# Will this change to a Trainium2 kernel pass its check?

The kernel runs 3 model parts in a row (lintf, moonenc, read2) on the 8 cores of one Trainium2 chip. It is written with Tile and Bass and kept as a source tree under src/, which a build step joins into one file. The check builds it, runs it in the instruction-level simulator with the race detector on, and compares the outputs with a reference. The source before the change passes.

## The change

~~~diff
--- a/src/moonenc/attend.py
+++ b/src/moonenc/attend.py
@@ -95,6 +95,7 @@
             out_of_psum(K, l, i)
         if i:
             values(K, l, i - 1)
+        spin(1)
     values(K, l, C.TILES - 1)
     divided(K, l)
     K.act.preload_act_table(AF.Gelu_apprx_tanh)
--- a/src/read2/config.py
+++ b/src/read2/config.py
@@ -6,8 +6,8 @@
 _WINDOWS = (
     ((5, "act"), (6, "dve"), (5, "act"), (6, "dve")),
     ((5, "act"), (7, "act"), (6, "act")), ((5, "act"), (7, "dve"), (6, "dve"), (5, "act"), (7, "dve")), ((5, "act"), (7, "act"), (6, "act")),
-    ((5, "act"), (7, "act"), (6, "act"), (5, "dve"), (7, "dve"), (6, "dve")), ((6, "act"), (7, "dve")),
-    ((6, "act"), (7, "dve"), (6, "act"), (7, "dve"), (6, "act"), (7, "dve"), (6, "act")),
+    ((5, "act"), (7, "act"), (6, "act"), (4, "dve"), (5, "act"), (7, "dve"), (6, "act"), (4, "dve"), (5, "dve"), (7, "act")),
+    ((6, "act"), (7, "dve")), ((6, "act"), (7, "dve"), (6, "dve")),
 )
 FILL = sum(_WINDOWS, ())
 _ENDS = [sum(map(len, _WINDOWS[: n + 1])) for n in range(len(_WINDOWS))]
--- a/src/read2/program.py
+++ b/src/read2/program.py
@@ -7,15 +7,16 @@
     K.dve.wait_ge(K.mm.dvC, 18)
     mlp.enter(K)
     fill.window(K, WINDOWS[4])
-    spin(8)
+    spin(1)
     mlp.hidden(K)
+    spin(4)
     mlp.partial(K)
     fill.window(K, WINDOWS[5])
     mlp.residual(K)
     spin(2)
     mlp.total(K)
     fill.window(K, WINDOWS[6])
-    spin(4)
+    spin(2)
 def leave(K):
     readout.run(K)
     combine.mixer(K)
~~~

## Review

The diff rewrites the window list in src/read2/config.py and, in src/read2/program.py, lowers two spin counts and adds a spin(4); src/moonenc/attend.py gains a spin(1). What do the rest of config.py's lines define, and what do the pairs such as (4, "dve") mean there?

~~~text
$ cat -n src/read2/config.py | sed -n '1,60p'
1	D, WIDE, EXTRA, HID, OWN, EPS = 576, 416, 160, 192, 16, 1e-6
2	KB, KP = 6, 96
3	GROUPS, TILES = 6, 8
4	HALF = 288
5	SLOT = (1, 2, 3, 0, 4, 5)
6	_WINDOWS = (
7	    ((5, "act"), (6, "dve"), (5, "act"), (6, "dve")),
8	    ((5, "act"), (7, "act"), (6, "act")), ((5, "act"), (7, "dve"), (6, "dve"), (5, "act"), (7, "dve")), ((5, "act"), (7, "act"), (6, "act")),
9	    ((5, "act"), (7, "act"), (6, "act"), (5, "dve"), (7, "dve"), (6, "dve")), ((6, "act"), (7, "dve")),
10	    ((6, "act"), (7, "dve"), (6, "act"), (7, "dve"), (6, "act"), (7, "dve"), (6, "act")),
11	)
12	FILL = sum(_WINDOWS, ())
13	_ENDS = [sum(map(len, _WINDOWS[: n + 1])) for n in range(len(_WINDOWS))]
14	WINDOWS = [range(end - len(w), end) for w, end in zip(_WINDOWS, _ENDS)]
~~~

config.py lines 6-14 showed FILL as the flattened pairs and WINDOWS as index ranges over it; the pairs' meaning is not stated there. The diff puts a first number 4 into window 4, which lines 7-10 did not contain. Where are FILL, WINDOWS and fill.window used, and where is spin defined and called?

~~~text
$ grep -rnE '\bFILL\b|\bWINDOWS\b|fill\.window|def spin|spin\(|def window' src
src/schedule.py:17:from src.read2.config import FILL
src/schedule.py:65:        fill.wait_all(K, K.pool, len(FILL))
src/common/warm.py:2:def spin(pe, ident, bank, count):
src/moonenc/mlp.py:20:    warm.spin(pe, K.c.ident, banks.bank(K.pairs, 6), 2)
src/moonenc/mlp.py:34:    warm.spin(pe, K.c.ident, banks.bank(K.pairs, 6), 2)
src/moonenc/attend.py:79:    def spin(count):
src/moonenc/attend.py:80:        warm.spin(K.pe, K.c.ident, banks.bank(K.pairs, 7), count)
src/moonenc/attend.py:85:    spin(3)
src/moonenc/program.py:7:from src.read2.config import WINDOWS
src/moonenc/program.py:15:    def spin(bank, count):
src/moonenc/program.py:16:        warm.spin(K.pe, K.c.ident, banks.bank(K.pairs, bank), count)
src/moonenc/program.py:22:    fill.wait_all(K, K.pe, WINDOWS[0].stop)
src/moonenc/program.py:28:            spin(4, 2)
src/moonenc/program.py:30:            fill.window(K, WINDOWS[1])
src/moonenc/program.py:31:            spin(4, 4)
src/moonenc/program.py:33:        spin(4, 2)
src/moonenc/program.py:38:            spin(0, 6)
src/moonenc/program.py:42:            fill.window(K, WINDOWS[2])
src/moonenc/program.py:43:            spin(0, 6)
src/moonenc/program.py:44:            fill.wait_all(K, K.pe, WINDOWS[2].stop)
src/moonenc/program.py:48:            spin(0, 3)
src/moonenc/program.py:49:            mlp.merge(K, l, lambda: (late.window(K, LC.LATE_WINDOWS[3]), spin(0, 6)))
src/moonenc/program.py:54:            spin(0, 3)
src/moonenc/program.py:55:            mlp.merge(K, l, lambda: (fill.window(K, WINDOWS[3]), spin(0, 5), K.pe.wait_ge(K.lm.y, 3)))
src/moonenc/program.py:56:            fill.wait_all(K, K.pe, WINDOWS[3].stop)
src/read2/config.py:12:FILL = sum(_WINDOWS, ())
src/read2/config.py:14:WINDOWS = [range(end - len(w), end) for w, end in zip(_WINDOWS, _ENDS)]
src/read2/fill.py:7:    gaps.wait_all(engine, K.rm.fd, K.rm.fa, C.FILL, units)
src/read2/fill.py:12:        gaps.wait_bank(pe, K.rm.fd, K.rm.fa, C.FILL, u)
src/read2/fill.py:15:        out = banks.half(K.pairs, C.FILL[u][0])
src/read2/fill.py:24:        if C.FILL[u][1] != engine:
src/read2/fill.py:27:        src = banks.half(K.pairs, C.FILL[u][0])
src/read2/fill.py:35:def window(K, units):
src/read2/program.py:3:from src.read2.config import WINDOWS
src/read2/program.py:5:    def spin(count):
src/read2/program.py:6:        warm.spin(K.pe, K.c.ident, banks.bank(K.pairs, 3), count)
src/read2/program.py:9:    fill.window(K, WINDOWS[4])
src/read2/program.py:10:    spin(8)
src/read2/program.py:13:    fill.window(K, WINDOWS[5])
src/read2/program.py:15:    spin(2)
(61 lines in all)
~~~

The grep showed FILL used in src/read2/fill.py lines 7-27 as bank and engine of each unit, and schedule.py line 65 waiting over len(FILL) on pool; spin uses bank 3 in read2/program.py. The listing prints 40 of 61 lines, so it is not complete. How does fill.py guard a bank, what does each unit write, and which memory does it drain to?

~~~text
$ cat -n src/read2/fill.py | sed -n '1,60p'
1	from src.common import banks, gaps, mm
2	from src.common.names import AF, P
3	from src.common.stream import RING
4	from src.read2 import config as C
5	from src.order import N
6	def wait_all(K, engine, units):
7	    gaps.wait_all(engine, K.rm.fd, K.rm.fa, C.FILL, units)
8	def turns(K, units):
9	    pe, R = K.pe, K.r
10	    for u in units:
11	        g, b = (u // 4, u % 4) if u < 24 else (u - 24, 4)
12	        gaps.wait_bank(pe, K.rm.fd, K.rm.fa, C.FILL, u)
13	        load = N[f"r.tab{g}"]
14	        pe.wait_ge(K.ring[load % RING], 16 * (load // RING + 1))
15	        out = banks.half(K.pairs, C.FILL[u][0])
16	        if b < 4:
17	            pairs = [(out[:, t * P : (t + 1) * P], R.tab[:, g * C.TILES + t, b * P : (b + 1) * P]) for t in range(C.TILES)]
18	        else:
19	            pairs = [(out[64 * (t // 4) : 64 * (t // 4) + 64, (t % 4) * P : (t % 4 + 1) * P], R.tab[:, g * C.TILES + t, 512:]) for t in range(C.TILES)]
20	        mm.turn(pe, K.c.ident, pairs).then_inc(K.rm.fp, 1)
21	def out(K, units, engine):
22	    R = K.r
23	    for u in units:
24	        if C.FILL[u][1] != engine:
25	            continue
26	        g, b = (u // 4, u % 4) if u < 24 else (u - 24, 4)
27	        src = banks.half(K.pairs, C.FILL[u][0])
28	        dst, src = (R.tabT[:, C.SLOT[g], b, :], src) if b < 4 else (R.tab4[:, g, :], src[:, :512])
29	        if engine == "dve":
30	            K.dve.wait_ge(K.rm.fp, u + 1)
31	            K.dve.tensor_copy(dst, src).then_inc(K.rm.fd, 1)
32	        else:
33	            K.act.wait_ge(K.rm.fp, u + 1)
34	            K.act.activation(dst, src, AF.Copy).then_inc(K.rm.fa, 1)
35	def window(K, units):
36	    turns(K, units)
37	    out(K, units, "act")
38	    out(K, units, "dve")
~~~

The same grep pointed to schedule.py line 65, where pool waits for the fill units by len(FILL), and line 17, which imports FILL. In which order do the program parts run around that wait, and what does pool do after it?

~~~text
$ cat -n src/schedule.py | sed -n '20,99p'
20	def setup(tc, ins):
21	    nc = tc.nc
22	    K = SimpleNamespace(tc=tc, nc=nc, pe=nc.tensor, act=nc.scalar, dve=nc.vector, pool=nc.gpsimd, sp=nc.sync)
23	    K.pairs, K.ring, K.c = banks.place(nc), stream.ring(tc), Consts(nc)
24	    K.made, K.vec, K.end, K.end2, K.gone, K.gone2 = (tc.alloc_semaphore(n) for n in ("made", "vec", "end", "end2", "gone", "gone2"))
25	    K.l, K.lm = LintfPlan(nc), LintfMarks(tc)
26	    K.m, K.mm = MoonencPlan(nc, K.l.y), MoonencMarks(tc)
27	    K.r, K.rm = Read2Plan(nc, K.m.y), Read2Marks(tc)
28	    K.ins = {n: {k[len(n) + 1 :]: v for k, v in ins.items() if k.startswith(n + "_")} for n in ("lintf", "moonenc", "read2")}
29	    return K
30	def weights(K):
31	    loads = lintf_loads.loads(K.l, K.c, K.ins["lintf"]) | moonenc_loads.loads(K.m, K.c, K.ins["moonenc"]) | read2_loads.loads(K.r, K.ins["read2"])
32	    stream.run(K.act, K, order.EARLY, order.N, loads)
33	    stream.run(K.sp, K, order.FIRST, order.N, loads)
34	    pid = K.sp.partition_id()
35	    loads |= lintf_loads.own(K.l, K.ins["lintf"], pid) | moonenc_loads.own(K.c, K.ins["moonenc"], pid)
36	    stream.run(K.sp, K, order.OWN + order.REST, order.N, loads)
37	def spread_results(K, y0, y1):
38	    K.pool.wait_ge(K.rm.land_h2, 16)
39	    exchange.gather(K.pool, y0[:, :, :], K.l.y[:], K.rm.land_y0, K.rm.sent, "R p f -> S R p f")
40	    exchange.gather(K.pool, y1[:, :, :], K.m.y[:], K.rm.land_y1, K.rm.sent, "R p f -> S R p f")
41	    K.sp.wait_ge(K.rm.land_y0, 16)
42	    K.sp.wait_ge(K.rm.land_y1, 16)
43	    K.sp.sem_inc(K.gone, 1)
44	def placed(K):
45	    own = [getattr(K.r, n) for n in K.r.READOUT]
46	    found = []
47	    for plan in (K.c, K.l, K.m, K.r):
48	        for v in vars(plan).values():
49	            found += v if isinstance(v, list) else list(v.values()) if isinstance(v, dict) else [v]
50	    found = [t for t in found if hasattr(t, "alloc_name") and all(t is not o for o in own)]
51	    both = [K.c.ident, K.r.h2A, K.r.tab, K.r.tabT, K.r.tab4, *K.pairs]
52	    return [t[:] for t in found + K.pairs], [t[:] for t in own + both if t is not K.r.finA]
53	def run(tc, ins, outs):
54	    K = setup(tc, ins)
55	    nc = tc.nc
56	    y = [nc.dram_tensor(f"y{n}_all", [8, 96, width], BF) for n, width in ((0, 1024), (1, 416))]
57	    layers, readout_only = placed(K)
58	    with tc.tile_critical(name="layers", done={(K.end, 1): layers, (K.gone, 1): [t[:, :, :] for t in y]}):
59	        K.act.preload_act_table(AF.Exp)
60	        weights(K)
61	        lintf.run(K)
62	        moonenc.run(K)
63	        read2.enter(K)
64	        spread_results(K, *y)
65	        fill.wait_all(K, K.pool, len(FILL))
66	        K.pool.sem_inc(K.end, 1)
67	    for n in range(2):
68	        nc.sync.dma_start(outs[n].rearrange("(i s r) c -> s i r c", s=8, r=16), y[n][:, :, :].rearrange("s (i r) c -> s i r c", r=16))
69	    tc.no_sync_barrier()
70	    with tc.tile_critical(name="readout", done={(K.end2, 1): readout_only, (K.gone2, 1): [K.r.finA[:]]}):
71	        read2.leave(K)
72	        K.sp.wait_ge(K.rm.land_fin, 16)
73	        K.sp.sem_inc(K.gone2, 1)
74	        for n in ("qkv0", "qkv1", "mix0", "mix1"):
75	            K.pool.wait_ge(getattr(K.mm, "out_" + n), 16)
76	        K.pool.wait_ge(K.lm.out_b, 16 * 2)
77	        K.pool.wait_ge(K.rm.sent, 16 * 8)
78	        K.pool.sem_inc(K.end2, 1)
79	    nc.sync.dma_start(outs[2][:, :], K.r.finA[:])
~~~

fill.py lines 10-20 showed each turn waits through gaps.wait_bank and for its ring load, then writes the half named by FILL; lines 28-34 drain it to R.tabT, or to R.tab4 from unit 24 on. schedule.py lines 44-66 showed pool waiting for 30 units before K.end. How is gaps.wait_bank defined?

~~~text
$ grep -rnE . src/common/gaps.py
1:def moved(table, u):
2:    engine = table[u][1]
3:    return engine, sum(e == engine for _, e in table[: u + 1])
4:def wait_out(engine, dve_mark, act_mark, table, u):
5:    by, count = moved(table, u)
6:    engine.wait_ge(dve_mark if by == "dve" else act_mark, count)
7:def wait_all(engine, dve_mark, act_mark, table, units):
8:    for by, mark in (("dve", dve_mark), ("act", act_mark)):
9:        engine.wait_ge(mark, sum(e == by for _, e in table[:units]))
10:def wait_bank(engine, dve_mark, act_mark, table, u):
11:    before = [w for w in range(u) if table[w][0] == table[u][0]]
12:    if before:
13:        wait_out(engine, dve_mark, act_mark, table, before[-1])
~~~

In fill.py lines 16-28, R.tab, R.tabT and R.tab4 are the source and destinations of the units, and units 21 to 24 now run in window 4. schedule.py line 27 builds them in Read2Plan, given K.m.y. Where does the plan of read2 place these tensors?

~~~text
$ cat -n src/read2/plan.py | sed -n '1,60p'
1	from src.common.arena import ZONES, Zone
2	from src.common.names import BF, F32, P
3	from src.read2.config import D, GROUPS, HID, KB, KP, OWN, TILES
4	class Plan:
5	    READOUT = ("stA", "pkA", "finA", "h2T", "pr", "pT", "o", "pack", "raw", "nm", "al", "gs", "stat", "cf", "cs", "small", "wide", "mixer", "fin")
6	    def __init__(self, nc, y):
7	        z = Zone(nc, "read", "r")
8	        self.gu = z.put("gu", [KP, KB, 2 * HID], BF)
9	        self.wd = z.put("wd", [KP, 2, D], BF)
10	        self.gain = z.put("gain", [OWN, 2, D], BF)
11	        self.h1A = z.put("h1A", [P, D], BF)
12	        self.ptA = z.put("ptA", [P, D], BF)
13	        self.h2A = z.put("h2A", [P, D], BF)
14	        self.stA = z.put("stA", [OWN, 8, 2], F32)
15	        self.tab = Zone(nc, "table", "r").put("tab", [P, GROUPS * TILES, D], BF)
16	        span = sum(ZONES[n][1] for n in ("mlp", "qkv", "x", "norm"))
17	        self.tabT = Zone(nc, "mlp", "r", span=span).put("tabT", [P, GROUPS, 4, 1024], BF)
18	        z = Zone(nc, "wo", "r")
19	        self.tab4 = z.put("tab4", [P, GROUPS, 512], BF)
20	        self.pkA = z.put("pkA", [P, D], BF)
21	        self.finA = z.put("finA", [P, D], BF)
22	        self.y = y[:OWN]
23	        z = Zone(nc, "turnw", "r")
24	        self.h1 = z.put("h1", [OWN, D], BF)
25	        self.hT = z.put("hT", [KP, KB, P], BF)
26	        self.th = z.put("th", [P, HID], F32)
27	        self.hid = z.put("hid", [P, HID], BF)
28	        self.hidT = z.put("hidT", [KP, 2, P], BF)
29	        self.part = z.put("part", [P, D], BF)
30	        self.h2 = z.put("h2", [OWN, D], BF)
31	        self.h2T = z.put("h2T", [P, 5, P], BF)
32	        self.pr = z.put("pr", [P, 2, 1024], BF)
33	        self.pT = z.put("pT", [P, 2, TILES, P], BF)
34	        self.o = z.put("o", [P, 2, D // 2], F32)
35	        self.pack = z.put("pack", [P, D], BF)
36	        self.st = z.put("st", [OWN, 2, 6], F32)
37	        self.mv = z.put("mv", [OWN, 2], F32)
38	        self.ms = z.put("ms", [OWN, 1], F32)
39	        self.rstd = z.put("rstd", [OWN, 1], F32)
40	        self.raw = z.put("raw", [P, 8], F32)
41	        self.nm = z.put("nm", [P, 8], F32)
42	        self.al = z.put("al", [P, 8], F32)
43	        self.gs = z.put("gs", [P, 8], F32)
44	        self.stat = z.put("stat", [P, 2], F32)
45	        self.cf = z.put("cf", [OWN, 8], F32)
46	        self.cs = z.put("cs", [OWN, 8], F32)
47	        self.small = z.put("small", [OWN, 8], F32)
48	        self.wide = z.put("wide", [OWN, 8, OWN], BF)
49	        self.mixer = z.put("mixer", [P, OWN], BF)
50	        self.fin = z.put("fin", [OWN, D], BF)
51	NAMES = ("pe", "ac", "dv", "po", "fp", "fd", "fa", "sc", "mx", "ex", "tn", "ev", "va", "acc", "peC", "acC", "dvC", "sent")
52	LANDS = ("h1", "pt", "h2", "st", "pk", "fin", "y0", "y1")
53	class Marks:
54	    def __init__(self, tc):
55	        for n in NAMES:
56	            setattr(self, n, tc.alloc_semaphore("r_" + n))
57	        for n in LANDS:
58	            setattr(self, "land_" + n, tc.alloc_semaphore("r_land_" + n, fresh=True))
~~~

plan.py lines 16-19 put tabT over zones mlp, qkv, x and norm, and tab4 first in zone wo; by fill.py lines 26-28 unit 24 writes tab4 slot 0, now in window 4 instead of window 6. gaps.py lines 10-13 wait for the last earlier unit of the same bank. Which other tensors lie in zone wo?

~~~text
$ grep -rnE 'Zone\(|"wo"|wo\b.*put|ZONES' src
src/common/arena.py:1:ZONES = {}
src/common/arena.py:6:        ZONES[name] = (at, size)
src/common/arena.py:9:      ("wo", 16384), ("mlp", 16384), ("qkv", 8192), ("x", 12288), ("norm", 12288), ("hid", 6144), ("keep", 28256)])
src/common/arena.py:10:END = max(a + n for a, n in ZONES.values())
src/common/arena.py:13:        self.nc, self.layer, (self.start, self.size) = nc, layer, ZONES[zone]
src/common/consts.py:6:        z = Zone(nc, "const", "c")
src/moonenc/plan.py:6:        z = Zone(nc, "turnw", "m")
src/moonenc/plan.py:10:        z = Zone(nc, "wo", "m")
src/moonenc/plan.py:13:        z = Zone(nc, "keep", "m", span=21696)
src/read2/plan.py:1:from src.common.arena import ZONES, Zone
src/read2/plan.py:7:        z = Zone(nc, "read", "r")
src/read2/plan.py:15:        self.tab = Zone(nc, "table", "r").put("tab", [P, GROUPS * TILES, D], BF)
src/read2/plan.py:16:        span = sum(ZONES[n][1] for n in ("mlp", "qkv", "x", "norm"))
src/read2/plan.py:17:        self.tabT = Zone(nc, "mlp", "r", span=span).put("tabT", [P, GROUPS, 4, 1024], BF)
src/read2/plan.py:18:        z = Zone(nc, "wo", "r")
src/read2/plan.py:23:        z = Zone(nc, "turnw", "r")
src/lintf/plan.py:6:            return Zone(nc, name, "l")
src/lintf/plan.py:12:        self.wo = zone("wo").put("wo", [P, 8, 1024], BF)
src/lintf/plan.py:19:        self.part = zone("wo").put("part", [P, 6, 1024], BF)
~~~

The grep showed zone wo holding lintf's wo and part (src/lintf/plan.py lines 12 and 19), a moonenc zone (src/moonenc/plan.py line 10) and tab4; part at the zone start is 6 x 1024 x 2 = 12288 bytes, and tab4 slot 0 is bytes 0 to 1024. Which lines of src write or read part, and does any wait involve out_b, the mark that pool awaits in schedule.py line 76?

~~~text
$ grep -rnE 'L\.part\b|K\.l\.part|\bl\.part\b|out_b\b|\.part\[|M\.wo\b|K\.m\.wo\b|def run|LATE_WINDOWS|LATE\b' src
src/schedule.py:53:def run(tc, ins, outs):
src/schedule.py:76:        K.pool.wait_ge(K.lm.out_b, 16 * 2)
src/common/stream.py:4:def run(queue, K, names, numbers, loads):
src/moonenc/attend.py:78:def run(K, l):
src/moonenc/program.py:13:def run(K):
src/moonenc/program.py:27:            late.window(K, LC.LATE_WINDOWS[0])
src/moonenc/program.py:37:            late.window(K, LC.LATE_WINDOWS[1])
src/moonenc/program.py:40:            late.wait_all(K, K.pe, LC.LATE_WINDOWS[1].stop)
src/moonenc/program.py:47:            late.window(K, LC.LATE_WINDOWS[2])
src/moonenc/program.py:49:            mlp.merge(K, l, lambda: (late.window(K, LC.LATE_WINDOWS[3]), spin(0, 6)))
src/read2/readout.py:30:def running_max(K, g):
src/read2/readout.py:85:def run(K):
src/read2/mlp.py:72:            dve.tensor_copy(R.part[:, at], acc).then_inc(T.dv, 1)
src/read2/mlp.py:75:            act.activation(R.part[:, at], acc, AF.Copy).then_inc(T.ac, 1)
src/read2/mlp.py:78:    exchange.scatter(pool, R.ptA[:], R.part[:], T.land_pt, T.sent, "R (S r) c -> S (R r) c", r=C.OWN)
src/lintf/config.py:7:LATE = ((5, "act"), (7, "act"), (6, "act"), (5, "act"), (7, "dve"), (6, "act"), (5, "dve"), (7, "dve"), (4, "act"), (5, "dve"), (7, "act"), (6, "act"))
src/lintf/config.py:8:LATE_WINDOWS = (range(0, 3), range(3, 7), range(7, 10), range(10, 12))
src/lintf/mlp.py:42:        dve.tensor_copy(L.part[:, i, : C.NEXT], acc).then_inc(M.pd, 1)
src/lintf/mlp.py:45:        act.activation(L.part[:, i, : C.NEXT], acc, AF.Copy).then_inc(M.pa, 1)
src/lintf/mlp.py:51:    dst, src = L.got[:, i : i + n, : C.NEXT], L.part[:, i : i + n, : C.NEXT]
src/lintf/plan.py:43:NAMES = ("pe1", "ac1", "dv1", "po1", "pe2", "ac2", "dv2", "pe3", "ac3", "dv3", "po3", "up", "hid", "dn", "pd", "pa", "sm", "bp", "bd", "ba", "bs", "y", "ready", "out_ready", "out_mix", "out_h", "out_p", "out_b")
src/lintf/late.py:10:        gaps.wait_bank(pe, M.bd, M.ba, C.LATE, u)
src/lintf/late.py:11:        acc = banks.bank(K.pairs, C.LATE[u][0])[:, : C.LATE_N]
src/lintf/late.py:13:        if C.LATE[u][1] == "dve":
src/lintf/late.py:15:            dve.tensor_copy(L.part[:, i, at], acc).then_inc(M.bd, 1)
src/lintf/late.py:18:            act.activation(L.part[:, i, at], acc, AF.Copy).then_inc(M.ba, 1)
src/lintf/late.py:22:    gaps.wait_all(pool, M.bd, M.ba, C.LATE, 6 * half + 6)
src/lintf/late.py:25:    exchange.scatter(pool, L.got[:, tiles, at], L.part[:, tiles, at], mark, M.out_b, "R (S r) i c -> S (R r) i c", r=16)
src/lintf/late.py:39:    gaps.wait_all(engine, K.lm.bd, K.lm.ba, C.LATE, units)
src/lintf/program.py:15:def run(K):
~~~

For the order around window 4: the diff shows K.dve.wait_ge(K.mm.dvC, 18), then mlp.enter, fill.window and mlp.hidden in read2/program.py; earlier grep lines of moonenc/program.py lines 22-56 show late.window and fill windows interleaved. Which late windows of lintf precede the read2 windows on PE, ACT and DVE, and what is waited between them?

~~~text
$ cat -n src/moonenc/program.py | sed -n '1,66p'
1	from src.common import banks, warm
2	from src.lintf import config as LC
3	from src.lintf import late
4	from src.moonenc import attend, mlp, normed, project
5	from src.moonenc import config as C
6	from src.read2 import fill
7	from src.read2.config import WINDOWS
8	def prepare(K):
9	    K.pool.memset(K.m.hM[96:, 3, :], 1.0).then_inc(K.mm.vec, 1)
10	    for n, t in enumerate((K.m.qT, K.m.kT)):
11	        K.pool.wait_ge(K.mm.vec, 3 + n)
12	        K.pool.memset(t[:], 0.0).then_inc(K.mm.vec, 1)
13	def run(K):
14	    M, T = K.m, K.mm
15	    def spin(bank, count):
16	        warm.spin(K.pe, K.c.ident, banks.bank(K.pairs, bank), count)
17	    for n, sends in (("ready", 1), ("mix", 1), ("h", 4), ("p", 4)):
18	        K.pool.wait_ge(getattr(K.lm, "out_" + n), 16 * sends)
19	    K.pool.sem_inc(T.vec, 1)
20	    for e in (K.pe, K.act, K.dve):
21	        e.wait_ge(T.vec, 6)
22	    fill.wait_all(K, K.pe, WINDOWS[0].stop)
23	    for l in range(2):
24	        K.dve.wait_ge(K.lm.y if l == 0 else T.dvC, 1 if l == 0 else C.DV_C)
25	        normed.rows(K, M.x0 if l == 0 else M.x[:], T.dvA, T.poA, l * C.PO_A, l * C.DV_A)
26	        if l == 0:
27	            late.window(K, LC.LATE_WINDOWS[0])
28	            spin(4, 2)
29	        else:
30	            fill.window(K, WINDOWS[1])
31	            spin(4, 4)
32	        normed.turned(K, M.hT, C.GAIN + 2 * l, 0, T.peA, T.acA, T.dvA, l * C.PE_A, l * C.AC_A, l * C.DV_A)
33	        spin(4, 2)
34	        project.sums(K, l)
35	        project.turn_by_position(K, l)
36	        if l == 0:
37	            late.window(K, LC.LATE_WINDOWS[1])
38	            spin(0, 6)
39	            late.send(K, 0)
40	            late.wait_all(K, K.pe, LC.LATE_WINDOWS[1].stop)
41	        else:
42	            fill.window(K, WINDOWS[2])
43	            spin(0, 6)
44	            fill.wait_all(K, K.pe, WINDOWS[2].stop)
45	        attend.run(K, l)
46	        if l == 0:
47	            late.window(K, LC.LATE_WINDOWS[2])
48	            spin(0, 3)
49	            mlp.merge(K, l, lambda: (late.window(K, LC.LATE_WINDOWS[3]), spin(0, 6)))
50	            late.send(K, 1)
51	            late.wait_all(K, K.pe, 12)
52	        else:
53	            late.total(K, 1)
54	            spin(0, 3)
55	            mlp.merge(K, l, lambda: (fill.window(K, WINDOWS[3]), spin(0, 5), K.pe.wait_ge(K.lm.y, 3)))
56	            fill.wait_all(K, K.pe, WINDOWS[3].stop)
57	        mlp.hidden(K, l)
58	        mlp.second(K, l)
~~~

The greps showed out_b named in schedule.py line 76, lintf/plan.py line 43 and lintf/late.py line 25, where pool's scatter reads part. Hazards: unit 24's tab4 write over part, bank 4 of units 18 and 22, bank 7 under attend's new spin, bank 3 under spin(4), and PE blocking in window 4. What tiles and columns does each send read, and what waits for it?

~~~text
$ cat -n src/lintf/late.py | sed -n '1,42p'
1	from src.common import banks, exchange, gaps, mm
2	from src.common.names import AF, OP, P
3	from src.lintf import config as C
4	def columns(n):
5	    return slice(C.NEXT + C.LATE_N * n, C.NEXT + C.LATE_N * (n + 1))
6	def window(K, units):
7	    pe, act, dve, L, M = K.pe, K.act, K.dve, K.l, K.lm
8	    for u in units:
9	        i, at = u // 2, columns(u % 2)
10	        gaps.wait_bank(pe, M.bd, M.ba, C.LATE, u)
11	        acc = banks.bank(K.pairs, C.LATE[u][0])[:, : C.LATE_N]
12	        mm.chain(pe, acc, [(L.hid[:, m, i * P : (i + 1) * P], L.wd[:, m, at]) for m in range(4)]).then_inc(M.bp, 1)
13	        if C.LATE[u][1] == "dve":
14	            dve.wait_ge(M.bp, u + 1)
15	            dve.tensor_copy(L.part[:, i, at], acc).then_inc(M.bd, 1)
16	        else:
17	            act.wait_ge(M.bp, u + 1)
18	            act.activation(L.part[:, i, at], acc, AF.Copy).then_inc(M.ba, 1)
19	def send(K, half):
20	    pool, L, M = K.pool, K.l, K.lm
21	    pool.wait_ge(K.mm.land_qkv0, 16)
22	    gaps.wait_all(pool, M.bd, M.ba, C.LATE, 6 * half + 6)
23	    tiles, at = slice(3 * half, 3 * half + 3), slice(C.NEXT, C.D)
24	    mark = M.land_b1 if half else M.land_b0
25	    exchange.scatter(pool, L.got[:, tiles, at], L.part[:, tiles, at], mark, M.out_b, "R (S r) i c -> S (R r) i c", r=16)
26	def total(K, pair):
27	    pe, dve, L, M, c = K.pe, K.dve, K.l, K.lm, K.c
28	    pe.wait_ge(M.land_b0, 16)
29	    pe.wait_ge(M.land_b1, 16)
30	    row = slice(C.ROW_D, C.ROW_D + 1)
31	    for n in range(2):
32	        at = columns(n)
33	        pairs = [(c.ones[row, :96], c.rows[row, at])] + [(c.pick[:, 80 - 16 * i : 176 - 16 * i], L.got[:, i, at]) for i in range(6)]
34	        acc = banks.bank(K.pairs, 2 * pair + n)[:96, : C.LATE_N]
35	        mm.chain(pe, acc, pairs).then_inc(M.bs, 1)
36	        dve.wait_ge(M.bs, n + 1)
37	        dve.tensor_tensor(L.y[:, at], acc, L.x2[:, at], OP.add).then_inc(M.y, 1)
38	def wait_all(K, engine, units):
39	    gaps.wait_all(engine, K.lm.bd, K.lm.ba, C.LATE, units)
~~~

late.py lines 19-29 showed send 0 reading part tiles 0 to 2 from column C.NEXT, with out_b unawaited there, while total makes PE wait for land_b0 and land_b1; moonenc/program.py line 53 puts that before merge in layer 1. Which banks do moonenc's attend and mlp hold, is bank 7 or 4 live there, and which landings lead to dvC?

~~~text
$ grep -rnE 'banks\.|spin\(|land_|dvC|for i in range\(C\.TILES' src/moonenc
src/moonenc/mlp.py:13:    pe.wait_ge(T.land_mix[l], 16)
src/moonenc/mlp.py:15:    out = banks.half(K.pairs, 0)
src/moonenc/mlp.py:18:    dve.tensor_copy(M.mT[:].rearrange("p b t -> p (b t)"), out[: C.KP, : 4 * C.OWN]).then_inc(T.dvC, 1)
src/moonenc/mlp.py:20:    warm.spin(pe, K.c.ident, banks.bank(K.pairs, 6), 2)
src/moonenc/mlp.py:21:    pe.wait_ge(T.dvC, dv0 + 1)
src/moonenc/mlp.py:22:    acc = banks.bank(K.pairs, 1)[: C.OWN, : C.D]
src/moonenc/mlp.py:25:    dve.tensor_tensor(M.x[:], acc, M.x0 if l == 0 else M.x[:], OP.add).then_inc(T.dvC, 1)
src/moonenc/mlp.py:26:    dve.wait_ge(T.dvC, dv0 + 2)
src/moonenc/mlp.py:28:    normed.rows(K, M.x[:], T.dvC, T.poC, l * C.PO_C, dv0 + 2)
src/moonenc/mlp.py:29:    normed.turned(K, M.hM, C.GAIN + 2 * l + 1, 1, T.peC, T.acC, T.dvC, pe0 + 2, l * C.AC_C, dv0 + 2)
src/moonenc/mlp.py:34:    warm.spin(pe, K.c.ident, banks.bank(K.pairs, 6), 2)
src/moonenc/mlp.py:35:    pe.wait_ge(T.dvC, l * C.DV_C + 8)
src/moonenc/mlp.py:39:        acc = banks.bank(K.pairs, 4 + g)
src/moonenc/mlp.py:54:    acc = banks.bank(K.pairs, 0)[: C.OWN, : C.D]
src/moonenc/mlp.py:66:    dve.tensor_tensor(M.x[:] if l == 0 else M.y[:], acc, M.x[:], OP.add).then_inc(T.dvC, 1)
src/moonenc/project.py:19:        mm.chain(pe, banks.bank(K.pairs, 2 + n)[: C.OWN, : C.D], [(M.hT[:, b, :], M.w[name][:, b, :]) for b in range(C.KB)]).then_inc(T.peA, 1)
src/moonenc/project.py:27:    v = banks.bank(K.pairs, 4)[: C.OWN, : C.D].rearrange("p (h e) -> p h e", e=C.E)
src/moonenc/project.py:43:    exchange.scatter(pool, M.qkvA[:], src, T.land_qkv[l], getattr(T, f"out_qkv{l}"), "R (i r) S c -> S (R r) i c", r=16)
src/moonenc/plan.py:35:NAMES = ("peA", "acA", "dvA", "poA", "peB", "acB", "dvB", "sc", "mx", "ex", "tn", "evd", "eva", "va", "peC", "acC", "dvC", "poC", "vec")
src/moonenc/plan.py:40:        self.land_qkv = [tc.alloc_semaphore(f"m_land_qkv{l}", fresh=True) for l in range(2)]
src/moonenc/plan.py:41:        self.land_qkv0, self.land_qkv1 = self.land_qkv
src/moonenc/plan.py:42:        self.land_mix = [tc.alloc_semaphore(f"m_land_mix{l}", fresh=True) for l in range(2)]
src/moonenc/plan.py:43:        self.land_mix0, self.land_mix1 = self.land_mix
src/moonenc/normed.py:22:        bank = banks.half(K.pairs, 2 * pair + n)
src/moonenc/normed.py:26:        bank = banks.half(K.pairs, 2 * pair + n)
src/moonenc/attend.py:7:    pe.wait_ge(T.land_qkv[l], 16)
src/moonenc/attend.py:8:    k0, k1, q0, q1 = (banks.half(K.pairs, n)[:52] for n in (4, 5, 7, 6))
src/moonenc/attend.py:48:    out = banks.half(K.pairs, 4 + i % 2)
src/moonenc/attend.py:52:    T, src, dst = K.mm, banks.half(K.pairs, 4 + i % 2)[:, :768], K.m.pT[:, i % 2].rearrange("p t q -> p (t q)")
src/moonenc/attend.py:66:    out = banks.bank(K.pairs, 6)[:, i * 52 : (i + 1) * 52]
src/moonenc/attend.py:74:    out = banks.bank(K.pairs, 6)[:, :312].rearrange("p (i e) -> p i e", e=52)
src/moonenc/attend.py:77:    exchange.scatter(pool, M.mixA[:], M.mix[:], T.land_mix[l], getattr(T, f"out_mix{l}"), "R (S r) i e -> S (i r) R e", r=16)
src/moonenc/attend.py:79:    def spin(count):
src/moonenc/attend.py:80:        warm.spin(K.pe, K.c.ident, banks.bank(K.pairs, 7), count)
src/moonenc/attend.py:85:    spin(3)
src/moonenc/attend.py:86:    for i in range(C.TILES):
src/moonenc/program.py:15:    def spin(bank, count):
src/moonenc/program.py:16:        warm.spin(K.pe, K.c.ident, banks.bank(K.pairs, bank), count)
src/moonenc/program.py:24:        K.dve.wait_ge(K.lm.y if l == 0 else T.dvC, 1 if l == 0 else C.DV_C)
src/moonenc/program.py:28:            spin(4, 2)
(48 lines in all)
~~~

The printed lines, 40 of 48, showed attend's spin on bank 7 after q0 at line 8, tiles on banks 4 to 6, hidden on 4 plus g, and no landing in moonenc/mlp.py after land_mix. Thus dvC 18 by itself may prove no remote receipt of part. Does read2/mlp.py's enter wait for land_h1 before window 4, which banks does it hold, and where is land_h1 awaited?

~~~text
$ cat -n src/read2/mlp.py | sed -n '1,80p'
1	from src.common import banks, exchange, mm, norm
2	from src.common.names import AF, OP
3	from src.common.stream import RING
4	from src.read2 import config as C
5	from src.order import N
6	def wait_load(K, engine, name):
7	    n = N["r." + name]
8	    engine.wait_ge(K.ring[n % RING], 16 * (n // RING + 1))
9	def inverse_rms(K, first, second, dv0, po0, meanwhile=None):
10	    dve, pool, R, T = K.dve, K.pool, K.r, K.rm
11	    mean, var = R.mv[:, 0:1], R.mv[:, 1:2]
12	    norm.moments(dve, R.st[:, 0:1], first, first.shape[-1])
13	    norm.moments(dve, R.st[:, 1:2], second, second.shape[-1]).then_inc(T.dv, 1)
14	    dve.wait_ge(T.dv, dv0 + 1)
15	    dve.bn_aggr(R.mv[:], R.st[:]).then_inc(T.dv, 1)
16	    dve.wait_ge(T.dv, dv0 + 2)
17	    dve.scalar_tensor_tensor(R.ms[:], mean, mean, var, OP.mult, OP.add).then_inc(T.dv, 1)
18	    dve.wait_ge(T.dv, dv0 + 3)
19	    dve.tensor_scalar(R.ms[:], R.ms[:], C.EPS, None, OP.add).then_inc(T.dv, 1)
20	    pool.wait_ge(T.dv, dv0 + 4)
21	    norm.inverse(pool, R.rstd[:], R.ms[:], K.c.half[: C.OWN]).then_inc(T.po, 1)
22	    if meanwhile:
23	        meanwhile()
24	    dve.wait_ge(T.po, po0 + 1)
25	def enter(K):
26	    dve, pool, R, T = K.dve, K.pool, K.r, K.rm
27	    inverse_rms(K, R.y, R.y[:, : C.EXTRA], 0, 0)
28	    wait_load(K, dve, "g_m")
29	    dve.scalar_tensor_tensor(R.h1[:, : C.WIDE], R.y, R.rstd[:], R.gain[:, 0, : C.WIDE], OP.mult, OP.mult)
30	    dve.scalar_tensor_tensor(R.h1[:, C.WIDE :], R.y[:, : C.EXTRA], R.rstd[:], R.gain[:, 0, C.WIDE :], OP.mult, OP.mult).then_inc(T.dv, 1)
31	    pool.wait_ge(T.dv, 5)
32	    exchange.gather(pool, R.h1A[:], R.h1[:], T.land_h1, T.sent, "R r c -> S (R r) c")
33	def hidden(K):
34	    pe, act, dve, R, T = K.pe, K.act, K.dve, K.r, K.rm
35	    x = R.h1A[:].rearrange("p (c b) -> p b c", b=C.KB)
36	    pe.wait_ge(T.land_h1, 16)
37	    turned = [banks.half(K.pairs, n)[: C.KP, :384] for n in range(2)]
38	    for n in range(2):
39	        mm.turn(pe, K.c.ident, [(turned[n][:, b * 128 : (b + 1) * 128], x[:, 3 * n + b, :]) for b in range(3)]).then_inc(T.pe, 1)
40	    dve.wait_ge(T.pe, 1)
41	    dve.tensor_copy(R.hT[:, 0:3, :].rearrange("p b t -> p (b t)"), turned[0]).then_inc(T.dv, 1)
42	    act.wait_ge(T.pe, 2)
43	    act.activation(R.hT[:, 3:6, :].rearrange("p b t -> p (b t)"), turned[1], AF.Copy).then_inc(T.ac, 1)
44	    for n in ("gate", "up"):
45	        wait_load(K, pe, n)
46	    pe.wait_ge(T.dv, 6)
47	    pe.wait_ge(T.ac, 1)
48	    acc = banks.bank(K.pairs, 2)
49	    mm.chain(pe, acc[:, : 2 * C.HID], [(R.hT[:, b, :], R.gu[:, b, :]) for b in range(C.KB)]).then_inc(T.pe, 1)
50	    act.wait_ge(T.pe, 3)
51	    act.activation(R.th[:], acc[:, : C.HID], AF.Tanh, scale=0.5).then_inc(T.ac, 1)
52	    dve.wait_ge(T.ac, 2)
53	    dve.scalar_tensor_tensor(R.th[:], R.th[:], 1.0, acc[:, : C.HID], OP.add, OP.mult).then_inc(T.dv, 1)
54	    dve.wait_ge(T.dv, 7)
55	    dve.scalar_tensor_tensor(R.hid[:], R.th[:], 0.5, acc[:, C.HID : 2 * C.HID], OP.mult, OP.mult).then_inc(T.dv, 1)
56	def partial(K):
57	    pe, act, dve, pool, R, T = K.pe, K.act, K.dve, K.pool, K.r, K.rm
58	    out = banks.half(K.pairs, 3)[: C.KP, :256]
59	    hid = R.hid[:].rearrange("p (c m) -> p m c", m=2)
60	    pe.wait_ge(T.dv, 8)
61	    mm.turn(pe, K.c.ident, [(out[:, m * 128 : (m + 1) * 128], hid[:, m, :]) for m in range(2)]).then_inc(T.pe, 1)
62	    dve.wait_ge(T.pe, 4)
63	    dve.tensor_copy(R.hidT[:].rearrange("p m t -> p (m t)"), out).then_inc(T.dv, 1)
64	    wait_load(K, pe, "wd")
65	    pe.wait_ge(T.dv, 9)
66	    for n in range(2):
67	        at = slice(n * C.HALF, (n + 1) * C.HALF)
68	        acc = banks.bank(K.pairs, 4 + n)[:, : C.HALF]
69	        mm.chain(pe, acc, [(R.hidT[:, m, :], R.wd[:, m, at]) for m in range(2)]).then_inc(T.pe, 1)
70	        if n == 0:
71	            dve.wait_ge(T.pe, 5)
72	            dve.tensor_copy(R.part[:, at], acc).then_inc(T.dv, 1)
73	        else:
74	            act.wait_ge(T.pe, 6)
75	            act.activation(R.part[:, at], acc, AF.Copy).then_inc(T.ac, 1)
76	    pool.wait_ge(T.dv, 10)
77	    pool.wait_ge(T.ac, 3)
78	    exchange.scatter(pool, R.ptA[:], R.part[:], T.land_pt, T.sent, "R (S r) c -> S (R r) c", r=C.OWN)
79	def residual(K):
80	    R, z = K.r, K.pairs[0][: C.OWN, :, : C.HALF]
~~~

read2/mlp.py lines 25-36 answered no: enter gathers h1 and PE awaits land_h1 in hidden, after window 4; partial holds banks 3, 4 and 5. land_pt is sent at line 78, but its wait was not shown. Unit 24's write of tab4 thus has no wait for land_h1 ahead of it. Open: C.NEXT and the body of exchange.scatter were not read. Does the check report a race on zone wo?

## Verdict

1. The change regroups FILL. Window 4 now holds units 15 to 24, window 5 units 25 and 26, window 6 units 27 to 29. Unit 24 moves from DVE after total to ACT before hidden.
2. Zone wo: fill.py 26-28 sends unit 24 to tab4 slot 0, bytes 0 to 1024. lintf/plan.py 19 puts part there. late.py 23-25 makes the first late send read tile 0 from column C.NEXT, likely 416, so bytes 832 to 1024 overlap.
3. That send's out_b is named as awaited in schedule.py 76, after the fills. late.total's land_b0 proves receipt from others, likely not that this core's send has been read everywhere.
4. Before, unit 24 followed hidden, where PE awaits land_h1 (read2/mlp.py 36). Each core likely gathers h1 after its late.total, so land_h1 closes the chain. Now unit 24 precedes that wait. dvC 18 does not help: moonenc/mlp.py's grep lines show no landing after land_mix, whose sends precede late.total.
5. Banks: partial's banks 4 and 5 follow T.dv 8, which DVE raises after draining units 22 and 23. Bank 3's spin precedes partial's turn on PE. Bank 7 in attend: the printed lines place some of the loop's tiles on banks 4 to 6 and none on bank 7; likely safe.
6. Blocking: unit 24 waits for unit 20's DVE drain, after enter; enter needs no PE work. No cycle was found.
7. Heaviest: step 4, an unordered tab4 write against the send's read. C.NEXT and exchange.scatter stay unread.

Forecast: data race.

## The check

~~~text
tile_stack_lintf_moonenc_read2.py: 41 modules, 1656 lines
E   concourse.bass_interp.WorkerRaceCondition: Worker process crashed during simulation: 1 (exit code 1), 2 (exit code 1), 3 (exit code 1), 4 (exit code 1), 5 (exit code 1), 6 (exit code 1), 7 (exit code 1), 8 (exit code 1)
E   Worker 1 raised bass_rust.RaceCondition: Single-core race (core 0)
E   WRITE(timed_kernel/r_tab4_174) without proper synchronization with prior op READ(timed_kernel/l_part_117) that updates l_out_b to 16, but this WRITE only waited on l_out_b >= 0. The prior op reads the source of core 0's remote-DMA group 11: 8 of 8 directions arrived; core 0 semaphore 160: arrival value 16, this WRITE is ordered after 16; core 1 semaphore 160: arrival value 16, this WRITE is ordered after 0; core 6 semaphore 160: arrival value 16, this WRITE is ordered after 0; core 4 semaphore 160: arrival value 16, this WRITE is ordered after 0; core 5 semaphore 160: arrival value 16, this WRITE is ordered after 0; core 7 semaphore 160: arrival value 16, this WRITE is ordered after 0; core 2 semaphore 160: arrival value 16, this WRITE is ordered after 0; core 3 semaphore 160: arrival value 16, this WRITE is ordered after 0 (semaphore values counted in increments since the start of the program).
E   Prior Instruction I-1338 :  PL RemoteDMABroadcastHostgenTriggerAnt wait:S[l_ba]>=5 out=[dt.bfloat16@timed_kernel/l_got_115_set+416:[[6144, 128], [1024, 3], [1, 608]]] in=[dt.bfloat16@timed_kernel/l_part_117_set+416:[[6144, 128], [1024, 3], [1, 608]]] contiguous_bytes=1216 remote_sem=160 remote_sem_name=l_land_b0 local_sem_update=SyncUpdate(sync_type='semaphore', id=150, ant_name='l_out_b', update_mode='sem-add-imm', update_value=16, update_reg=None) src_stride_d=4194304 src_stride_i=262144 src_stride_j=2048 dst_stride_s=4194304 dst_stride_i=262144 dst_stride_j=2048 dim_i=16 dim_j=3 dst_shared=False cce=0 cce_dtype=0 replica_group_size=8 port_peer_only=False  layer=timed_kernel
E   Current Instruction I-2398 : ACT Activation wait:S[r_fp]>=25 out=[dt.bfloat16@timed_kernel/r_tab4_174_set:[[3072, 128], [1, 512]]] in=[dt.bfloat16@pair3_set+1024:[[2048, 128], [1, 512]], 0, 1, 0] func=ActivationFunctionType.Copy  update:S[r_fa]++1 layer=timed_kernel
E   Prior READ AP: PhysicalAccessPattern(ap=[[6144, 16], [1024, 3], [1, 608]], offset=416, dtype=dt.bfloat16, dynamic_ap_info=None, memref='timed_kernel/l_part_117', memsetref='timed_kernel/l_part_117_set', shape_register=None, bass_ap=None)
E   Current WRITE AP: PhysicalAccessPattern(ap=[[3072, 128], [1, 512]], offset=0, dtype=dt.bfloat16, dynamic_ap_info=None, memref='timed_kernel/r_tab4_174', memsetref='timed_kernel/r_tab4_174_set', shape_register=None, bass_ap=None)
E   Shadow view of prior READ:970
E   Shadow view of current WRITE:506
E   Prior Instruction Traceback:
E     File "test_sim_stack_lintf_moonenc_read2.py", line 1161, in test_tile_stack_lintf_moonenc_read2
E       _rtest()
E     File "test_sim_stack_lintf_moonenc_read2.py", line 867, in test_tile_stack_lintf_moonenc_read2
E       _ret = tile_stack_lintf_moonenc_read2_kernel(tc, ins, outs)
E     File "src/main.py:12, in tile_stack_lintf_moonenc_read2_kernel
E       schedule__run(tc, ins, outs)
E     File "src/schedule.py:62, in schedule__run
E       moonenc_program__run(K)
E     File "src/moonenc/program.py:39, in moonenc_program__run
E       lintf_late__send(K, 0)
E     File "src/lintf/late.py:25, in lintf_late__send
E       common_exchange__scatter(pool, L.got[:, tiles, at], L.part[:, tiles, at], mark, M.out_b, "R (S r) i c -> S (R r) i c", r=16)
E     File "src/common/exchange.py:2, in common_exchange__scatter
E       return pool.remote_dma_broadcast_einops(dst, src, remote_sem=recv, local_sem=local, rearrange=pattern, sizes=sizes or None)
E     File "concourse/bass.py", line 830, in remote_dma_broadcast_einops
E   Current Instruction Traceback:
E     File "test_sim_stack_lintf_moonenc_read2.py", line 1161, in test_tile_stack_lintf_moonenc_read2
E       _rtest()
E     File "test_sim_stack_lintf_moonenc_read2.py", line 867, in test_tile_stack_lintf_moonenc_read2
E       _ret = tile_stack_lintf_moonenc_read2_kernel(tc, ins, outs)
E     File "src/main.py:12, in tile_stack_lintf_moonenc_read2_kernel
E       schedule__run(tc, ins, outs)
E     File "src/schedule.py:63, in schedule__run
E       read2_program__enter(K)
E     File "src/read2/program.py:9, in read2_program__enter
E       read2_fill__window(K, read2_config__WINDOWS[4])
E     File "src/read2/fill.py:37, in read2_fill__window
E       read2_fill__out(K, units, "act")
E     File "src/read2/fill.py:34, in read2_fill__out
E       K.act.activation(dst, src, common_names__AF.Copy).then_inc(K.rm.fa, 1)
E   caused by RuntimeError: in instruction I-2398: OpDebugInfo(OpDebugInfoData { op_name: None, tensorizer_id: None, filename: Some("tile_stack_lintf_moonenc_read2.py"), lineno: Some(1112), bass_funcname: Some("read2_fill__out"), kernel_name: Some("test_tile_stack_lintf_moonenc_read2:timed_kernel"), 
E   (The other workers' errors are in this exception's `raised`, and on stderr.)
1 failed
~~~

## Finding the cause

The result answered yes: unit 24's ACT write of r_tab4 races with the first late send's read of l_part, ordered after core 0's own landing but after 0 on the seven others. A regrouping that moves unit 24 behind hidden's wait for land_h1 touches the window borders. Which lines of src index WINDOWS or await land_h1 or land_b0?

~~~text
$ grep -rnE '[^_]WINDOWS\[|land_h1|land_b0|land_b1|NEXT =|NEXT,' src
src/moonenc/program.py:22:    fill.wait_all(K, K.pe, WINDOWS[0].stop)
src/moonenc/program.py:30:            fill.window(K, WINDOWS[1])
src/moonenc/program.py:42:            fill.window(K, WINDOWS[2])
src/moonenc/program.py:44:            fill.wait_all(K, K.pe, WINDOWS[2].stop)
src/moonenc/program.py:55:            mlp.merge(K, l, lambda: (fill.window(K, WINDOWS[3]), spin(0, 5), K.pe.wait_ge(K.lm.y, 3)))
src/moonenc/program.py:56:            fill.wait_all(K, K.pe, WINDOWS[3].stop)
src/read2/mlp.py:32:    exchange.gather(pool, R.h1A[:], R.h1[:], T.land_h1, T.sent, "R r c -> S (R r) c")
src/read2/mlp.py:36:    pe.wait_ge(T.land_h1, 16)
src/read2/program.py:9:    fill.window(K, WINDOWS[4])
src/read2/program.py:14:    fill.window(K, WINDOWS[5])
src/read2/program.py:18:    fill.window(K, WINDOWS[6])
src/lintf/config.py:6:NEXT, LATE_N = 416, 304
src/lintf/late.py:23:    tiles, at = slice(3 * half, 3 * half + 3), slice(C.NEXT, C.D)
src/lintf/late.py:24:    mark = M.land_b1 if half else M.land_b0
src/lintf/late.py:28:    pe.wait_ge(M.land_b0, 16)
src/lintf/late.py:29:    pe.wait_ge(M.land_b1, 16)
src/lintf/program.py:71:    fill.window(K, WINDOWS[0])
~~~

The grep showed window 4 at read2/program.py line 9, PE's land_h1 wait in read2/mlp.py line 36, land_b0 and land_b1 waits in late.py lines 28-29, and NEXT as 416, so bytes 832 to 1024 overlap. Does moving the last pair of window 4 to the head of window 5 remove the race and leave the rest passing?

The message names ACT's write of r_tab4 for unit 24 (fp at least 25), unordered with the READ of l_part by the scatter of late.send(K, 0). The send reads tile 0 from column 416, bytes 832 upward; the write covers bytes 0 to 1024 of the same zone wo. It is ordered after arrival 16 on core 0, and after 0 on the seven others. The other cores' arrivals are awaited by their PE in late.total, and this core can learn of them from their later h1 gathers, through land_h1 in hidden. The new tenth pair of window 4 in src/read2/config.py puts unit 24 ahead of that wait. In window 5 its PE turn follows hidden, so the drain follows land_h1.

~~~diff
--- a/src/read2/config.py
+++ b/src/read2/config.py
@@ -6,8 +6,8 @@
 _WINDOWS = (
     ((5, "act"), (6, "dve"), (5, "act"), (6, "dve")),
     ((5, "act"), (7, "act"), (6, "act")), ((5, "act"), (7, "dve"), (6, "dve"), (5, "act"), (7, "dve")), ((5, "act"), (7, "act"), (6, "act")),
-    ((5, "act"), (7, "act"), (6, "act"), (4, "dve"), (5, "act"), (7, "dve"), (6, "act"), (4, "dve"), (5, "dve"), (7, "act")),
-    ((6, "act"), (7, "dve")), ((6, "act"), (7, "dve"), (6, "dve")),
+    ((5, "act"), (7, "act"), (6, "act"), (4, "dve"), (5, "act"), (7, "dve"), (6, "act"), (4, "dve"), (5, "dve")),
+    ((7, "act"), (6, "act"), (7, "dve")), ((6, "act"), (7, "dve"), (6, "dve")),
 )
 FILL = sum(_WINDOWS, ())
 _ENDS = [sum(map(len, _WINDOWS[: n + 1])) for n in range(len(_WINDOWS))]
~~~

The check likely passes: unit 24 keeps bank 7 and ACT, and its turn now follows PE's wait for land_h1, which carries the other cores' receipt of the first late send. The 30 units and the counts of fd and fa stay as they are.

~~~text
tile_stack_lintf_moonenc_read2.py: 41 modules, 1656 lines
Relative error of output 0 in the simulator: 3.094e-03
Relative error of output 1 in the simulator: 3.558e-03
Relative error of output 2 in the simulator: 8.988e-03
1 passed
~~~

## Why

The regrouping in src/read2/config.py put unit 24 into window 4, ahead of hidden in src/read2/program.py. ACT's write of tab4 slot 0, bytes 0 to 1024 of zone wo, overlaps part tile 0, which the first late send in src/lintf/late.py reads from byte 832. The race detector found that write ordered after the arrival on core 0 (l_land_b0), but not after those on the other seven cores. Moving unit 24 alone into window 5, after hidden and partial, passed. The runs do not isolate which step in between supplies the order; the lines point to PE's wait for land_h1 in hidden.

In these runs unit 24's tab4 write over part failed with unit 24 ahead of hidden, and held with it after hidden, in window 6 originally and window 5 after the patch.

Read before the verdict: src/read2/config.py:1-60, src/read2/fill.py:1-60, src/schedule.py:20-99, src/read2/plan.py:1-60, src/moonenc/program.py:1-66, src/lintf/late.py:1-42, src/read2/mlp.py:1-80.
